# Will this change to a Trainium2 kernel pass its check?

The kernel runs 4 model parts in a row (moonenc, mixerb, ret350, qwenmoe) on the 8 cores of one Trainium2 chip. It is written with Tile and Bass and kept as a source tree under src/, which a build step joins into one file. The check builds it, runs it in the instruction-level simulator with the race detector on, and compares the outputs with a reference. The source before the change passes.

## The change

~~~diff
--- a/src/common/arena.py
+++ b/src/common/arena.py
@@ -5,7 +5,7 @@
 SMALL_MOONENC, SMALL_MIXERB, SMALL_RET350, SMALL_QWENMOE = 4608, 7168, 13824, 14336
 HAND = 19456
 WORK = 26752
-SPARE = WORK + 27 * 1024
+SPARE = WORK + 24192
 LAND = 60416
 LAND_MIXERB = LAND + 18944
 TABLES_RET350 = LAND + 22016
--- a/src/common/consts.py
+++ b/src/common/consts.py
@@ -9,11 +9,12 @@
         ("mv", [128, 8], F32),
     ]
 def build(nc, c):
+    nc.gpsimd.memset(c["minus_half"], -0.5)
     nc.gpsimd.memset(c["ones"], 1.0)
-    nc.gpsimd.memset(c["minus_half"], -0.5)
     nc.gpsimd.affine_select(
         c["ident"], c["ones"], pattern=[[-1, 128]], compare_op=ALU.is_equal, fill=0.0, base=0, channel_multiplier=1
     )
+def build_late(nc, c):
     nc.gpsimd.memset(c["pick"], 1.0)
     nc.gpsimd.affine_select(
         c["pick"], c["pick"], pattern=[[-1, 24], [0, 80]], compare_op=ALU.is_equal, fill=0.0, base=0, channel_multiplier=1
--- /dev/null
+++ b/src/common/warm.py
@@ -0,0 +1,8 @@
+def run(k, count, pair, half=1):
+    moving = k.c["ones"].unsqueeze(1).to_broadcast([128, 4, 128])
+    out = k.arena.bank(pair, half).rearrange("p (a b) -> p a b", a=4)
+    with k.tc.tile_critical(name="warm", done={(k.warm, 1): [k.c["ones"], k.arena.pairs[pair][:]]}):
+        for i in range(count):
+            mm = k.nc.tensor.matmul(out, k.c["ones"], moving, start=True, stop=True)
+        mm.then_inc(k.warm, 1)
+
--- a/src/mixerb/load.py
+++ b/src/mixerb/load.py
@@ -1,4 +1,4 @@
-from src.mixerb.config import OWN, TB, WIDTH
+from src.mixerb.config import OWN, WIDTH
 from src.moonenc.config import SEGMENTS
 def small(k, t):
     nc, ins = k.nc, k.ins
@@ -19,13 +19,14 @@
     for at, n, first in SEGMENTS:
         rows = ins["mixerb_w_tu0"][first : first + 8 * n, :].rearrange("(r t) f -> t r f", t=n)
         out.append((t["w_tu0"], t["w_tu0"][at : at + n], rows))
-    for at, n, first in SEGMENTS:
-        for b in range(TB):
-            cols = ins["mixerb_w_td0"][b * 128 : b * 128 + 128, first : first + 8 * n].rearrange("p (r t) -> p r t", t=n)
-            out.append((t["w_td0"], t["w_td0"][:, b, :, at : at + n], cols))
+    out.append((t["td_raw"], t["td_raw"], ins["mixerb_w_td0"].rearrange("(b p) n -> p b n", p=128)))
     out.append((t["w_c0up"], t["w_c0up"], ins["mixerb_w_c0up"].rearrange("(b p) n -> p b n", p=128)))
     return out
 def down(k, t):
     src = k.ins["mixerb_w_c0down"].rearrange("(b p) n -> p b n", p=128)
     return [(t["w_c0down"], t["w_c0down"][:, 6 * i : 6 * i + 6], src[:, 6 * i : 6 * i + 6]) for i in range(4)]
+def owner_order(k, t):
+    for at, n, first in SEGMENTS:
+        src = t["td_raw"][:, :, first : first + 8 * n].rearrange("p b (r t) -> p b r t", t=n)
+        k.nc.gpsimd.tensor_copy(t["w_td0"][:, :, :, at : at + n], src)
 
--- a/src/mixerb/plan.py
+++ b/src/mixerb/plan.py
@@ -35,6 +35,7 @@
     t = a.pack(arena.SMALL_MIXERB, arena.SMALL_RET350, SMALL)
     t |= a.pack(arena.HAND + 1664, arena.WORK, [("xm", [OWN, WIDTH], BF16), ("y1", [OWN, 1024], BF16)])
     t |= a.pack(arena.SLOT_C, arena.SLAB, WEIGHTS)
+    t |= a.pack(arena.SPARE + 5632, arena.LAND, [("td_raw", [128, TB, 8 * OWN], BF16)])
     t |= a.pack(arena.SLOT_A, arena.SLOT_B, [("w_c0down", [128, FB, WIDTH], BF16)])
     t |= a.pack(arena.WORK, arena.LAND, WORK)
     t |= a.pack(arena.LAND_MIXERB, arena.TABLES_RET350, LAND)
--- a/src/mixerb/run.py
+++ b/src/mixerb/run.py
@@ -3,6 +3,7 @@
 def prepare(k, t):
     k.nc.gpsimd.tensor_copy(t["gb32"][:, 0, :], t["g_c0"])
     k.nc.gpsimd.tensor_copy(t["gb32"][:, 1, :], t["b_c0"])
+    load.owner_order(k, t)
 def mix(k, t):
     rows.run(k, k.ticks[0], t)
     exchange.scatter(k, "rows", t["h_all"], t["hm"], "R p (S c) -> S p R c")
--- a/src/moonenc/load.py
+++ b/src/moonenc/load.py
@@ -1,9 +1,9 @@
 from concourse import bass
 from src.common.types import ALU
 from src.moonenc.config import HEAD, KB, SEGMENTS
-def tokens(k, engine, dst, name):
+def tokens(k, engine, pid, dst, name):
     for at, rows, first in SEGMENTS:
-        engine.dma_start(out=dst[at : at + rows, :], in_=k.ins[name][bass.ds(first + k.pid * rows, rows), :])
+        engine.dma_start(out=dst[at : at + rows, :], in_=k.ins[name][bass.ds(first + pid * rows, rows), :])
 def weights(k, w, i):
     out = []
     for n in ("w_k", "w_v", "w_q", "w_o", "w_up"):
@@ -24,7 +24,7 @@
         nc.vector.tensor_copy(c2[:, :, j], t["cos"])
     nc.vector.tensor_scalar(s2[:, :, 0], t["sin"], -1.0, None, op0=ALU.mult)
     nc.vector.tensor_copy(s2[:, :, 1], t["sin"])
-    nc.gpsimd.memset(t["qk"], 0.0)
-    nc.gpsimd.memset(t["qT"], 0.0)
-    nc.gpsimd.memset(t["v"].rearrange("p (h e) -> p h e", e=HEAD + 1)[:, :, HEAD], 1.0)
+    nc.vector.memset(t["qk"], 0.0)
+    nc.vector.memset(t["qT"], 0.0)
+    nc.vector.memset(t["v"].rearrange("p (h e) -> p h e", e=HEAD + 1)[:, :, HEAD], 1.0)
 
--- a/src/moonenc/normed.py
+++ b/src/moonenc/normed.py
@@ -1,18 +1,18 @@
 from src.common import norm, transposes
 from src.common.types import ALU
 from src.moonenc.config import EPS, KB, NB, OWN
-def run(k, s, t, gain):
+def run(k, s, t, x, gain):
     nc, a = k.nc, k.arena
     ps = a.bank16(0, 0)[0:KB, 0 : NB * OWN].rearrange("p (b t) -> p b t", t=OWN)
     done = {}
     with k.tc.tile_critical(name="normed", done=done):
-        norm.moments(k, s, [t["x"]], EPS, 0)
-        norm.apply(k, s, t["x"], t["h"], 1)
+        norm.moments(k, s, [x], EPS, 0)
+        norm.apply(k, s, x, t["h"], 1)
         nc.tensor.wait_ge(s.dve, 4)
         transposes.blocks(nc, ps, t["h"], k.c["ident"], KB).then_inc(s.pe, 1)
         nc.vector.wait_ge(s.pe, 1)
         nc.vector.tensor_tensor(t["hT"], ps, gain.unsqueeze(2).to_broadcast([KB, NB, OWN]), op=ALU.mult).then_inc(s.dve, 1)
-        done[s.dve, 5] = [t["x"], k.c["stats"], k.c["mv"], t["h"], t["hT"], t["gain"], a.pairs[0][:]]
+        done[s.dve, 5] = [x, k.c["stats"], k.c["mv"], t["h"], t["hT"], t["gain"], a.pairs[0][:]]
         done[s.pool, 1] = [k.c["mv"], k.c["minus_half"]]
         done[s.pe, 1] = [t["h"], k.c["ident"], a.pairs[0][:]]
 
--- a/src/moonenc/run.py
+++ b/src/moonenc/run.py
@@ -1,13 +1,19 @@
 from src.common import exchange
-from src.moonenc import attention, ffn, normed, output, qkv
-def project(k, t, w, i):
-    normed.run(k, k.ticks[0], t, t["gain"][:, 0, i, :])
+from src.moonenc import attention, ffn, load, normed, output, qkv
+def start(k, t):
+    normed.run(k, k.ticks[0], t, t["x16"], t["gain"][:, 0, 0, :])
+    load.tables(k, t)
+    k.nc.vector.tensor_copy(t["x"], t["x16"])
+def normed_rows(k, t, which, i):
+    normed.run(k, k.ticks[which], t, t["x"], t["gain"][:, which, i, :])
+def project(k, t, w):
     qkv.run(k, k.ticks[1], t, w)
+def send(k, t, w, i):
     exchange.gather(k, f"k{i}", w["k_all"], t["kT"], "R p f -> S p R f")
     exchange.gather(k, f"v{i}", w["v_all"], t["v"], "R (j i) e -> S (R i) j e", sizes={"i": 16})
 def finish(k, t, w, i, whole, to):
     attention.run(k, k.ticks[2], t, w)
     output.run(k, k.ticks[0], t, w)
-    normed.run(k, k.ticks[1], t, t["gain"][:, 1, i, :])
+    normed_rows(k, t, 1, i)
     ffn.run(k, k.ticks[2], t, w, i, whole, to)
 
--- a/src/ret350/load.py
+++ b/src/ret350/load.py
@@ -27,22 +27,20 @@
             at = bass.ds(half * 32 + 16 * u, 16)
             nc.vector.tensor_copy(dst[:, u], t[n + "_k"].rearrange("p (r g) -> p r g", g=64)[:, :, at])
     nc.vector.tensor_copy(t["ld"], t["ld16"])
-    nc.gpsimd.memset(t["foff"][:, 0:1], 0.0)
-    nc.gpsimd.memset(t["foff"][:, 1:2], 256.0)
-    off = t["foff"][:, bass.ds(half, 1)]
+    nc.gpsimd.iota(t["gap0"], pattern=[[16, 2], [32, 8], [1, 16]], base=0, channel_multiplier=0)
+    for g in range(4):
+        for f in range(2):
+            out = t["off0"][32 * g : 32 * g + 32, f, :]
+            nc.gpsimd.iota(out, pattern=[[-64, 4]], base=256 * f - 256 * (g % 2) - 32 * (g // 2), channel_multiplier=-1)
+    nc.vector.tensor_copy(t["gap1"], t["gap0"])
+    nc.vector.tensor_copy(t["off1"], t["off0"].rearrange("p f c -> p (f c)"))
+    nc.vector.tensor_copy(t["off"], t["off1"][:, bass.ds(half * 4, 4)])
     for c in range(4):
-        for g in range(4):
-            rows = slice(32 * g, 32 * g + 32)
-            for u in range(2):
-                out = t["gap0"][rows].rearrange("p (u r i) -> p u r i", u=2, i=16)[:, u]
-                first = 16 * u - 256 * (g % 2) - 32 * (g // 2) - 64 * c
-                nc.gpsimd.iota(out, pattern=[[32, 8], [1, 16]], base=first, channel_multiplier=-1)
-        fade = t["fade"][:, c, :]
-        nc.vector.tensor_copy(t["gap1"], t["gap0"])
+        fade, off = t["fade"][:, c, :], t["off"][:, c : c + 1]
         nc.vector.tensor_scalar(t["gap2"], t["gap1"], off, 0.0, op0=ALU.add, op1=ALU.max)
         nc.scalar.activation(fade, t["gap2"], ACT.Exp, scale=t["ld"])
-        nc.vector.tensor_scalar(t["gap2"], t["gap1"], off, 0.0, op0=ALU.add, op1=ALU.is_ge)
-        nc.vector.scalar_tensor_tensor(fade, t["gap2"], K_SCALE, fade, op0=ALU.mult, op1=ALU.mult)
+        nc.vector.tensor_scalar(t["gap3"], t["gap1"], off, 0.0, op0=ALU.add, op1=ALU.is_ge)
+        nc.vector.scalar_tensor_tensor(fade, t["gap3"], K_SCALE, fade, op0=ALU.mult, op1=ALU.mult)
     nc.gpsimd.memset(t["sel"], 0.0)
     by_row = k.c["ident"].rearrange("p (h f i) -> p f i h", h=4, f=2)
     with nc.allow_low_precision(reason="zeros and ones"):
--- a/src/ret350/plan.py
+++ b/src/ret350/plan.py
@@ -5,7 +5,9 @@
     ("rg16", [128, 2, NB], BF16),
     ("ld16", [128, 1], BF16),
     ("ld", [128, 1], F32),
-    ("foff", [128, 2], F32),
+    ("off0", [128, 2, 4], I32),
+    ("off1", [128, 8], F32),
+    ("off", [128, 4], F32),
     ("sel", [128, 2, OWN], BF16),
 ]
 SCRATCH = [
@@ -59,7 +61,8 @@
 def place(a):
     t = a.pack(arena.SMALL_RET350, arena.SMALL_QWENMOE, SMALL)
     t |= a.pack(arena.HAND + 5248, arena.WORK, [("y2", [OWN, WIDTH], BF16)])
-    t |= a.pack(arena.SPARE, arena.LAND, SCRATCH)
+    t |= a.pack(arena.SPARE, arena.SPARE + 5632, SCRATCH)
+    t["gap3"] = a.put("gap3", [128, Q], F32, arena.SPARE)
     t |= a.pack(arena.TABLES_RET350, arena.SLOT_A, TABLES)
     t |= a.pack(arena.SLOT_B, arena.SLOT_C, WEIGHTS)
     t |= a.pack(arena.SLOT_C, arena.SLAB, [("rw_up", [128, NB, FF], BF16)])
--- a/src/schedule.py
+++ b/src/schedule.py
@@ -1,4 +1,5 @@
-from src.common import arena, consts, exchange, stream, ticks
+from src.common import arena, consts, exchange, stream, ticks, warm
+from src.common.types import ACT
 from src.mixerb import load as mixerb_load
 from src.mixerb import plan as mixerb_plan
 from src.mixerb import run as mixerb
@@ -18,8 +19,7 @@
         self.tc, self.nc, self.ins, self.outs = tc, tc.nc, ins, outs
         self.arena = arena.Arena(self.nc)
         self.c = self.arena.pack(arena.CONST, arena.SMALL_MOONENC, consts.plan())
-        self.pid = self.nc.partition_id()
-        self.half = self.pid % 2
+        self.warm = tc.alloc_semaphore("warm")
         self.landed = {}
         self.ticks, self.ring = ticks.alloc(tc), stream.ring(tc)
         self.rows = exchange.rows_buffers(self.nc, {"y0": [80, 416], "y1": [80, 768], "y2": [64, 1024]})
@@ -35,23 +35,33 @@
         nc = k.nc
         l0, l1 = (moonenc_load.weights(k, w, i) for i, w in enumerate(layers))
         stream.issue(k, nc.scalar, l0[0:3], 0)
-        moonenc_load.tokens(k, nc.sync, me["x16"], "moonenc_x")
-        moonenc_load.tokens(k, nc.scalar, me["cos"], "moonenc_cos")
-        moonenc_load.tokens(k, nc.scalar, me["sin"], "moonenc_sin")
+        k.pid = nc.sync.partition_id()
+        moonenc_load.tokens(k, nc.sync, k.pid, me["x16"], "moonenc_x")
+        pid = nc.scalar.partition_id()
+        moonenc_load.tokens(k, nc.scalar, pid, me["cos"], "moonenc_cos")
+        moonenc_load.tokens(k, nc.scalar, pid, me["sin"], "moonenc_sin")
         moonenc_load.small(k, me)
         consts.build(nc, k.c)
-        moonenc_load.tables(k, me)
-        nc.vector.tensor_copy(me["x"], me["x16"])
-        moonenc.project(k, me, layers[0], 0)
+        nc.scalar.activation(k.c["minus_half"][:, 1:2], k.c["minus_half"][:, 0:1], ACT.Exp)
+        warm.run(k, 16, 3)
+        moonenc.start(k, me)
+        warm.run(k, 8, 3)
+        moonenc.project(k, me, layers[0])
+        moonenc.send(k, me, layers[0], 0)
+        consts.build_late(nc, k.c)
+        warm.run(k, 24, 3)
         stream.issue(k, nc.sync, l0[3:] + l1[0:3], 3, after="v0")
         mixerb_load.small(k, mx)
         ret350_load.small(k, rt)
         qwenmoe_load.small(k, qw)
         stream.issue(k, nc.sync, l1[3:], 9)
         moonenc.finish(k, me, layers[0], 0, me["x"], me["x"])
-        moonenc.project(k, me, layers[1], 1)
+        moonenc.normed_rows(k, me, 0, 1)
+        moonenc.project(k, me, layers[1])
+        moonenc.send(k, me, layers[1], 1)
         stream.issue(k, nc.sync, mixerb_load.weights(k, mx) + mixerb_load.down(k, mx)[0:3], 12, after="v1")
         mixerb.prepare(k, mx)
+        k.half = nc.vector.partition_id() % 2
         ret350_load.tables(k, rt)
         qwenmoe_load.tables(k, qw)
         moonenc.finish(k, me, layers[1], 1, mx["xm"], mx["xm"][:, 0:416])
@@ -61,10 +71,9 @@
         mixerb.mlp(k, mx)
         exchange.store_rows(k, "y0", mx["xm"][:, 0:416], k.outs[0])
         ret350.project(k, rt, mx["y1"])
-        stream.issue(k, nc.sync, ret350_load.weights(k, rt, ("w_up",)), 34, after="hr")
+        stream.issue(k, nc.sync, ret350_load.weights(k, rt, ("w_up", "w_down")), 34, after="hr")
         ret350.retain(k, rt)
-        stream.issue(k, nc.sync, ret350_load.weights(k, rt, ("w_down",)), 35, after="po")
-        stream.issue(k, nc.sync, qwenmoe_load.weights(k, qw), 36)
+        stream.issue(k, nc.sync, qwenmoe_load.weights(k, qw), 36, after="po")
         ret350.finish(k, rt, mx["y1"])
         exchange.store_rows(k, "y1", mx["y1"][:, 0:768], k.outs[1])
         qwenmoe_load.fold(k, qw)
~~~

## Review

The change moves SPARE, adds td_raw, gap3 and a warm matmul on arena banks. What do the slots, the pack and put functions and the banks in src/common/arena.py look like?

~~~text
$ cat -n src/common/arena.py | sed -n '1,80p'
1	import math
2	from src.common.types import BF16, BYTES, F32
3	SLAB = 207 * 1024
4	CONST = 0
5	SMALL_MOONENC, SMALL_MIXERB, SMALL_RET350, SMALL_QWENMOE = 4608, 7168, 13824, 14336
6	HAND = 19456
7	WORK = 26752
8	SPARE = WORK + 27 * 1024
9	LAND = 60416
10	LAND_MIXERB = LAND + 18944
11	TABLES_RET350 = LAND + 22016
12	SLOT_A = 90240
13	SLOT_B = SLOT_A + 37440
14	SLOT_C = SLOT_B + 37440
15	class Arena:
16	    def __init__(self, nc):
17	        self.nc = nc
18	        self.base = -(-nc.sbuf_base // 64) * 64
19	        nc.alloc_sbuf_tensor("slab", [128, (SLAB + 64) // 2], BF16)
20	        self.pairs = [nc.alloc_psum_tensor(f"pair{i}", [128, 1024], F32) for i in range(4)]
21	    def put(self, name, shape, dtype, offset):
22	        assert offset % 32 == 0, (name, offset)
23	        assert offset + math.prod(shape[1:]) * BYTES[dtype] <= SLAB, (name, offset)
24	        flat = self.nc.alloc_sbuf_tensor_at(
25	            name, [shape[0], math.prod(shape[1:])], dtype, offset=self.base + offset
26	        )
27	        return flat[:] if len(shape) == 2 else split(flat[:], shape[1:])
28	    def pack(self, base, limit, rows):
29	        out, at = {}, base
30	        for name, shape, dtype in rows:
31	            out[name] = self.put(name, shape, dtype, at)
32	            at += -(-math.prod(shape[1:]) * BYTES[dtype] // 32) * 32
33	        assert at <= limit, (base, at, limit)
34	        return out
35	    def bank(self, pair, half=None):
36	        t = self.pairs[pair]
37	        return split(t[:], [2, 512]) if half is None else t[:, half * 512 : half * 512 + 512]
38	    def bank16(self, pair, half):
39	        return self.bank(pair, half).bitcast(BF16)
40	def split(ap, dims):
41	    names = "abcdef"[: len(dims)]
42	    sizes = dict(zip(names, dims))
43	    return ap.rearrange(f"p ({' '.join(names)}) -> p {' '.join(names)}", **sizes)
~~~

The slots are fixed byte offsets: the new SPARE is 26752 + 24192 = 50944, and pack asserts only its own limit, so overlapping packs are not refused there. The change gives shapes in named sizes: td_raw is [128, TB, 8 * OWN]. The byte counts still need the numbers. Which values do TB and OWN have in the config files?

~~~text
$ grep -rnE '^[A-Z0-9_, ]+ = ' src
src/qwenmoe/config.py:1:TOKENS = 256
src/qwenmoe/config.py:2:WIDTH = 2048
src/qwenmoe/config.py:3:HALF_WIDTH = 1024
src/qwenmoe/config.py:4:OWN = 32
src/qwenmoe/config.py:5:HEADS = 2
src/qwenmoe/config.py:6:HEAD = 128
src/qwenmoe/config.py:7:ROT = 64
src/qwenmoe/config.py:8:COLS = 256
src/qwenmoe/config.py:9:NB = 8
src/qwenmoe/config.py:10:EPS = 1e-06
src/qwenmoe/config.py:11:SCALE = 0.088388348
src/qwenmoe/config.py:12:MASK = -(2.0**100)
src/qwenmoe/config.py:13:_ALL = ("core_a", "core_b", "hbm")
src/qwenmoe/config.py:14:SPLIT = {"qwenmoe_" + n: (None, _ALL) for n in ("w_q", "w_k", "w_v", "w_o")}
src/qwenmoe/plan.py:4:SMALL = [
src/qwenmoe/plan.py:17:WEIGHTS = [
src/qwenmoe/plan.py:23:FOLD = [
src/qwenmoe/plan.py:29:WORK = [
src/qwenmoe/plan.py:50:LAND = [
src/mixerb/config.py:1:TOKENS = 640
src/mixerb/config.py:2:WIDTH = 768
src/mixerb/config.py:3:FIRST = 416
src/mixerb/config.py:4:OWN = 80
src/mixerb/config.py:5:CH = 96
src/mixerb/config.py:6:TF = 384
src/mixerb/config.py:7:TB = 3
src/mixerb/config.py:8:FF = 3072
src/mixerb/config.py:9:FB = 24
src/mixerb/config.py:10:NB = 6
src/mixerb/config.py:11:EPS = 1e-06
src/mixerb/config.py:12:GROUPS = [(0, 6), (6, 12), (12, 18), (18, 24)]
src/mixerb/config.py:13:SPLIT = {}
src/mixerb/plan.py:4:SMALL = [
src/mixerb/plan.py:15:WEIGHTS = [
src/mixerb/plan.py:20:WORK = [
src/mixerb/plan.py:30:LAND = [
src/ret350/config.py:1:TOKENS = 512
src/ret350/config.py:2:WIDTH = 1024
src/ret350/config.py:3:FIRST = 768
src/ret350/config.py:4:OWN = 64
(115 lines in all)
~~~

With TB = 3 and OWN = 80, td_raw takes 3 x 640 x 2 = 3840 bytes, so 56576 to 60416, exactly up to LAND. Which tiles does src/moonenc/plan.py hold in WORK, up to SPARE?

~~~text
$ cat -n src/moonenc/plan.py | sed -n '1,70p'
1	from src.common import arena
2	from src.common.types import BF16, F32
3	from src.moonenc.config import CHUNKS, FB, FF, HEAD, HEADS, KB, NB, OWN, PAIRS, ROT, WIDTH
4	WEIGHTS = [
5	    ("w_q", [KB, NB, WIDTH], BF16),
6	    ("w_k", [KB, NB, WIDTH], BF16),
7	    ("w_v", [KB, NB, WIDTH], BF16),
8	    ("w_o", [KB, NB, WIDTH], BF16),
9	    ("w_up", [KB, NB, FF], BF16),
10	    ("w_down", [128, FB, WIDTH], BF16),
11	]
12	SMALL = [
13	    ("cos", [OWN, ROT // 2], BF16),
14	    ("sin", [OWN, ROT // 2], BF16),
15	    ("turn_c", [OWN, ROT], F32),
16	    ("turn_s", [OWN, ROT], F32),
17	    ("gain", [KB, 2, 2, NB], BF16),
18	    ("b_up", [FB, 2, 128], BF16),
19	    ("b_down", [1, 2, WIDTH], BF16),
20	]
21	HAND = [
22	    ("x", [OWN, WIDTH], F32),
23	]
24	WORK = [
25	    ("x16", [OWN, WIDTH], BF16),
26	    ("h", [OWN, WIDTH], BF16),
27	    ("hT", [KB, NB, OWN], BF16),
28	    ("qk", [OWN, 2, HEADS, 64], BF16),
29	    ("t1", [OWN, HEADS, ROT], F32),
30	    ("t2", [OWN, HEADS, ROT], F32),
31	    ("qT", [128, PAIRS, 2 * OWN], BF16),
32	    ("kT", [128, PAIRS * OWN], BF16),
33	    ("v", [OWN, HEADS * (HEAD + 1)], BF16),
34	    ("keys", [128, CHUNKS, PAIRS, 128], BF16),
35	    ("nmax", [128, 8], F32),
36	    ("diag", [128, 5, 128], BF16),
37	    ("pT", [128, CHUNKS, HEADS * OWN], BF16),
38	    ("rsum", [OWN, HEADS], F32),
39	    ("hid", [128, FB, OWN], BF16),
40	]
41	LAND = [
42	    ("k_all", [128, 8, PAIRS * OWN], BF16),
43	    ("v_all", [128, CHUNKS, HEADS * (HEAD + 1)], BF16),
44	]
45	def place(a):
46	    t = a.pack(arena.SMALL_MOONENC, arena.SMALL_MIXERB, SMALL)
47	    t |= a.pack(arena.HAND, arena.WORK, HAND)
48	    t |= a.pack(arena.WORK, arena.SPARE, WORK)
49	    layers = []
50	    for i, slot in enumerate((arena.SLOT_A, arena.SLOT_B)):
51	        w = a.pack(slot, slot + 37440, [(f"{n}{i}", s, d) for n, s, d in WEIGHTS])
52	        land = a.pack(arena.LAND + i * 9472, arena.LAND_MIXERB, [(f"{n}{i}", s, d) for n, s, d in LAND])
53	        layers.append({n[:-1]: ap for n, ap in (w | land).items()})
54	    return t, layers
~~~

The plan lines fix which tiles moonenc holds, but their byte sizes need numbers that the earlier list cut off. Which values do the constants in src/moonenc/config.py have, KB, NB and OWN among them?

~~~text
$ grep -rnE . src/moonenc/config.py
1:LAYERS = 2
2:TOKENS = 640
3:WIDTH = 416
4:HEADS = 8
5:HEAD = 52
6:ROT = 32
7:FF = 1664
8:EPS = 1e-05
9:SCALE = 0.138675049
10:OWN = 80
11:KB = 104
12:NB = 4
13:FB = 13
14:PAIRS = 4
15:CHUNKS = 5
16:SEGMENTS = [(0, 32, 128), (32, 32, 384), (64, 16, 0)]
17:SPLIT = {}
~~~

Sizes are now known: moonenc WORK sums to 24128 bytes, under 24192. Open hazards include pid or half registers and minus_half column 1. The schedule change makes k.pid a register of nc.sync and k.half one of nc.vector. Which lines over the whole of src/ use pid, half or the partition id?

~~~text
$ grep -rnE '\bpid\b|k\.half|partition_id|\bhalf \*' src
src/qwenmoe/output.py:5:    at = bass.ds((k.pid % 4) * COLS, COLS)
src/mixerb/channels.py:47:            cols = slice(half * 384, half * 384 + 384)
src/schedule.py:21:        self.pid = self.nc.partition_id()
src/schedule.py:22:        self.half = self.pid % 2
src/ret350/mix.py:39:                    lhs, rhs = t["mT"][:, j, u * 128 : u * 128 + 128], t["rw_o"][:, j, half * 512 : half * 512 + 512]
src/ret350/head.py:64:        at = bass.ds(k.half * 32 + 16 * u, 16)
src/ret350/ffn.py:11:            x = y1[0:OWN, half * 512 : half * 512 + 512]
src/ret350/ffn.py:15:                part = t["po_all"][:, u * 1024 + half * 512 : u * 1024 + half * 512 + 512]
src/ret350/ffn.py:27:            hr = t["hr"][:, half * 512 : half * 512 + 512]
src/ret350/ffn.py:44:            cols = slice(half * 512, half * 512 + 512)
src/ret350/load.py:16:    half = k.half
src/ret350/load.py:24:        src = t[n + "_k"].rearrange("p (r g) -> p r g", g=64)[:, :, bass.ds(half * 32, 32)]
src/ret350/load.py:27:            at = bass.ds(half * 32 + 16 * u, 16)
src/common/arena.py:37:        return split(t[:], [2, 512]) if half is None else t[:, half * 512 : half * 512 + 512]
src/moonenc/load.py:6:        engine.dma_start(out=dst[at : at + rows, :], in_=k.ins[name][bass.ds(first + k.pid * rows, rows), :])
src/moonenc/qkv.py:42:            nc.vector.tensor_copy(t["qT"][rows, :, half * OWN : half * OWN + OWN], qflip[rows]).then_inc(s.dve, 1)
~~~

The register hazard stays. On which engine does src/qwenmoe/output.py use k.pid at line 5?

~~~text
$ cat -n src/qwenmoe/output.py | sed -n '1,60p'
1	from concourse import bass
2	from src.common.types import ALU
3	from src.qwenmoe.config import COLS, HEADS
4	def residual(k, t, rows):
5	    at = bass.ds((k.pid % 4) * COLS, COLS)
6	    for u in range(2):
7	        k.nc.sync.dma_start(out=t["res"][:, u, :], in_=rows[4 * u : 4 * u + 4, 32:64, at])
8	def run(k, s, t):
9	    nc, a = k.nc, k.arena
10	    done = {}
11	    with k.tc.tile_critical(name="qwen_output", done=done):
12	        for h in range(HEADS):
13	            for u in range(2):
14	                ps = a.bank(0, u)[:, 0:COLS]
15	                for r in range(8):
16	                    lhs = t[f"mix{h}_all"][:, r, u * 128 : u * 128 + 128]
17	                    mm = nc.tensor.matmul(ps, lhs, t["qw_o"][:, HEADS * r + h, :], start=h == 0 and r == 0, stop=h == 1 and r == 7)
18	                if h == 1:
19	                    mm.then_inc(s.pe, 1)
20	        for u in range(2):
21	            nc.vector.wait_ge(s.pe, 1 + u)
22	            y = t["y3"][:, u * COLS : u * COLS + COLS]
23	            nc.vector.tensor_tensor(y, a.bank(0, u)[:, 0:COLS], t["res"][:, u, :], op=ALU.add).then_inc(s.dve, 1)
24	        done[s.pe, 2] = [t["mix0_all"], t["mix1_all"], t["qw_o"], a.pairs[0][:]]
25	        done[s.dve, 2] = [t["y3"], t["res"], a.pairs[0][:]]
~~~

The other register is k.half, which the change sets from nc.vector. On which engine does src/ret350/head.py use it at line 64?

~~~text
$ cat -n src/ret350/head.py | sed -n '1,75p'
1	from concourse import bass
2	from src.common.types import ACT, ALU
3	from src.ret350.config import NB, OWN, Q, TOKENS, V
4	def run(k, s, t):
5	    nc, a = k.nc, k.arena
6	    kps, qps = a.bank(1), a.bank(2)
7	    vps = [a.bank(3, 0), a.bank(3, 1), a.bank(0, 0), a.bank(0, 1)]
8	    done = {}
9	    with k.tc.tile_critical(name="ret_project", done=done):
10	        spread(k, s, t)
11	        for b in range(NB):
12	            nc.tensor.wait_ge(s.dve, b + 1)
13	            for j in range(2):
14	                mm = nc.tensor.matmul(kps[:, j, :], parity(t["rw_k"], j)[:, b], t["hk"][:, b, :], start=b == 0, stop=b == NB - 1)
15	        mm.then_inc(s.pe, 1)
16	        nc.tensor.wait_ge(s.dve, 10)
17	        for j in range(2):
18	            for b in range(NB):
19	                mm = nc.tensor.matmul(qps[:, j, 0:Q], parity(t["rw_q"], j)[:, b], t["hq"][:, b, :], start=b == 0, stop=b == NB - 1)
20	        mm.then_inc(s.pe, 1)
21	        for c, ps in enumerate(vps):
22	            for b in range(NB):
23	                lhs = t["hk"][:, b, c * 128 : c * 128 + 128]
24	                mm = nc.tensor.matmul(ps, lhs, t["rw_v"][:, b, :], start=b == 0, stop=b == NB - 1)
25	            mm.then_inc(s.pe, 1)
26	            nc.scalar.wait_ge(s.pe, 3 + c)
27	            nc.scalar.copy(t["vv"][:, c, :], ps).then_inc(s.act, 1)
28	        turn(nc, s, t, kps, t["k2"], "k", TOKENS, 1, 10)
29	        turn(nc, s, t, qps, t["q2"], "q", Q, 2, 16)
30	        nc.tensor.wait_ge(s.dve, 22)
31	        for c in range(4):
32	            ps = kps[:, c // 2, (c % 2) * Q : (c % 2) * Q + Q]
33	            for j in range(2):
34	                lhs = t["k2"][:, j, c * 128 : c * 128 + 128]
35	                mm = nc.tensor.matmul(ps, lhs, t["q2"][:, j, :], start=c % 2 == 0 and j == 0, stop=j == 1, skip_group_check=True)
36	            if c % 2 == 1:
37	                mm.then_inc(s.pe, 1)
38	        for u in range(2):
39	            for b in range(NB):
40	                lhs = t["hq"][:, b, u * 128 : u * 128 + 128]
41	                mm = nc.tensor.matmul(qps[:, u, :], lhs, t["rw_g"][:, b, :], start=b == 0, stop=b == NB - 1)
42	            mm.then_inc(s.pe, 1)
43	        for half in range(2):
44	            nc.vector.wait_ge(s.pe, 7 + half)
45	            out = t["rp"][:, 2 * half : 2 * half + 2, :].rearrange("p c q -> p (c q)")
46	            fade = t["fade"][:, 2 * half : 2 * half + 2, :].rearrange("p c q -> p (c q)")
47	            nc.vector.tensor_tensor(out, kps[:, half, :], fade, op=ALU.mult).then_inc(s.dve, 1)
48	        for u in range(2):
49	            nc.scalar.wait_ge(s.pe, 9 + u)
50	            nc.scalar.activation(t["th"][:, u, :], qps[:, u, :], ACT.Tanh, scale=0.5).then_inc(s.act, 1)
51	            nc.vector.wait_ge(s.act, 5 + u)
52	            nc.vector.scalar_tensor_tensor(t["sg"][:, u, :], t["th"][:, u, :], 1.0, qps[:, u, :], op0=ALU.add, op1=ALU.mult).then_inc(s.dve, 1)
53	        done[s.act, 6] = [t["vv"], t["th"], *(p[:] for p in a.pairs)]
54	        done[s.pe, 10] = [*(t[n] for n in ("rw_k", "rw_q", "rw_v", "rw_g", "hk", "hq", "k2", "q2")), *(p[:] for p in a.pairs)]
55	        tables = ("cos_k", "sin_k", "cos_q", "sin_q", "fade")
56	        done[s.dve, 26] = [*(t[n] for n in ("hr_all", "hk", "hq", "k2", "q2", "ta", "tb", "rp", "sg", "th", *tables)), *(p[:] for p in a.pairs)]
57	def spread(k, s, t):
58	    nc = k.nc
59	    src = t["hr_all"].rearrange("p r (b g) -> p b r g", b=NB)
60	    for b in range(NB):
61	        nc.vector.tensor_copy(t["hk"][:, b].rearrange("p (r g) -> p r g", g=OWN), src[:, b]).then_inc(s.dve, 1)
62	    dst = t["hq"].rearrange("p b (u r i) -> p u b r i", u=2, i=16)
63	    for u in range(2):
64	        at = bass.ds(k.half * 32 + 16 * u, 16)
65	        nc.vector.tensor_copy(dst[:, u], src[:, :, :, at]).then_inc(s.dve, 1)
66	def parity(w, j):
67	    return w.rearrange("p b (n two) -> p b two n", two=2)[:, :, j, :]
68	def turn(nc, s, t, ps, out, which, n, pe, dve):
69	    c, sn = t["cos_" + which], t["sin_" + which]
70	    ta, tb = t["ta"][:, 0:n], t["tb"][:, 0:n]
71	    nc.vector.wait_ge(s.pe, pe)
72	    for j, last in ((0, ALU.subtract), (1, ALU.add)):
73	        nc.vector.wait_ge(s.dve, dve + 3 * j)
74	        nc.vector.tensor_tensor(ta, ps[:, j, 0:n], c, op=ALU.mult).then_inc(s.dve, 1)
75	        nc.vector.tensor_tensor(tb, ps[:, 1 - j, 0:n], sn, op=ALU.mult).then_inc(s.dve, 1)
~~~

The registers in output.py and head.py are covered. Which engine does each line of src/ret350/load.py use that takes the half offset?

~~~text
$ cat -n src/ret350/load.py | sed -n '1,60p'
1	from concourse import bass
2	from src.common.types import ACT, ALU, AX
3	from src.ret350.config import HALF, K_SCALE, Q
4	def small(k, t):
5	    nc, ins = k.nc, k.ins
6	    with nc.allow_non_contiguous_dma(reason="columns, once"):
7	        for j, n in enumerate(("g_a", "g_m")):
8	            nc.sync.dma_start(out=t["rg16"][:, j, :], in_=ins["ret350_" + n].rearrange("(b p) -> p b", p=128))
9	        nc.sync.dma_start(out=t["ld16"], in_=ins["ret350_log_decay"].rearrange("(o n) -> o n", o=1).to_broadcast([128, 1]))
10	    for j, n in enumerate(("cos", "sin")):
11	        nc.sync.dma_start(out=t["trig"][:, j], in_=ins["ret350_" + n].rearrange("(c p) n -> p c n", p=128))
12	def weights(k, t, names):
13	    return [(t["r" + n], t["r" + n], k.ins["ret350_" + n].rearrange("(b p) n -> p b n", p=128)) for n in names]
14	def tables(k, t):
15	    nc, a = k.nc, k.arena
16	    half = k.half
17	    for j, n in enumerate(("cos", "sin")):
18	        ps = a.bank16(0, j)[:, 0:512]
19	        for c in range(4):
20	            nc.tensor.transpose(ps[:, c * 128 : c * 128 + 128], t["trig"][:, j, c, :], k.c["ident"])
21	        dst = t[n + "_k"].rearrange("p (r f t) -> p f r t", f=2, t=32)
22	        for f in range(2):
23	            nc.vector.tensor_copy(dst[:, f], ps.rearrange("p (f r t) -> p f r t", f=2, t=32)[:, f])
24	        src = t[n + "_k"].rearrange("p (r g) -> p r g", g=64)[:, :, bass.ds(half * 32, 32)]
25	        dst = t[n + "_q"].rearrange("p (u r i) -> p u r i", u=2, i=16)
26	        for u in range(2):
27	            at = bass.ds(half * 32 + 16 * u, 16)
28	            nc.vector.tensor_copy(dst[:, u], t[n + "_k"].rearrange("p (r g) -> p r g", g=64)[:, :, at])
29	    nc.vector.tensor_copy(t["ld"], t["ld16"])
30	    nc.gpsimd.memset(t["foff"][:, 0:1], 0.0)
31	    nc.gpsimd.memset(t["foff"][:, 1:2], 256.0)
32	    off = t["foff"][:, bass.ds(half, 1)]
33	    for c in range(4):
34	        for g in range(4):
35	            rows = slice(32 * g, 32 * g + 32)
36	            for u in range(2):
37	                out = t["gap0"][rows].rearrange("p (u r i) -> p u r i", u=2, i=16)[:, u]
38	                first = 16 * u - 256 * (g % 2) - 32 * (g // 2) - 64 * c
39	                nc.gpsimd.iota(out, pattern=[[32, 8], [1, 16]], base=first, channel_multiplier=-1)
40	        fade = t["fade"][:, c, :]
41	        nc.vector.tensor_copy(t["gap1"], t["gap0"])
42	        nc.vector.tensor_scalar(t["gap2"], t["gap1"], off, 0.0, op0=ALU.add, op1=ALU.max)
43	        nc.scalar.activation(fade, t["gap2"], ACT.Exp, scale=t["ld"])
44	        nc.vector.tensor_scalar(t["gap2"], t["gap1"], off, 0.0, op0=ALU.add, op1=ALU.is_ge)
45	        nc.vector.scalar_tensor_tensor(fade, t["gap2"], K_SCALE, fade, op0=ALU.mult, op1=ALU.mult)
46	    nc.gpsimd.memset(t["sel"], 0.0)
47	    by_row = k.c["ident"].rearrange("p (h f i) -> p f i h", h=4, f=2)
48	    with nc.allow_low_precision(reason="zeros and ones"):
49	        for u in range(2):
50	            out = t["sel"][:, u].rearrange("p (f u i) -> p u f i", f=2, u=2)[:, u]
51	            nc.vector.tensor_reduce(out, by_row, axis=AX.X, op=ALU.add)
~~~

k.pid is used on nc.sync in output.py and k.half on nc.vector in head.py and load.py, so the registers fit. The activation into minus_half[:, 1:2] needs the shape of that tile. Which shapes and types do minus_half and the other constants have in src/common/consts.py, and in which order are they built?

~~~text
$ grep -rnE . src/common/consts.py
1:from src.common.types import ALU, BF16, F32
2:def plan():
3:    return [
4:        ("ident", [128, 128], BF16),
5:        ("ones", [128, 128], BF16),
6:        ("minus_half", [128, 8], F32),
7:        ("pick", [24, 24, 80], BF16),
8:        ("stats", [128, 24], F32),
9:        ("mv", [128, 8], F32),
10:    ]
11:def build(nc, c):
12:    nc.gpsimd.memset(c["ones"], 1.0)
13:    nc.gpsimd.memset(c["minus_half"], -0.5)
14:    nc.gpsimd.affine_select(
15:        c["ident"], c["ones"], pattern=[[-1, 128]], compare_op=ALU.is_equal, fill=0.0, base=0, channel_multiplier=1
16:    )
17:    nc.gpsimd.memset(c["pick"], 1.0)
18:    nc.gpsimd.affine_select(
19:        c["pick"], c["pick"], pattern=[[-1, 24], [0, 80]], compare_op=ALU.is_equal, fill=0.0, base=0, channel_multiplier=1
20:    )
~~~

The readers of minus_half in src/ are in the norm code. Which columns of minus_half does src/common/norm.py read?

~~~text
$ grep -rnE . src/common/norm.py
1:from src.common.types import ALU
2:def moments(k, s, parts, eps, dve):
3:    nc, n, rows = k.nc, len(parts), rows_of(parts[0])
4:    stats, mv = k.c["stats"][rows], k.c["mv"][rows]
5:    for i, part in enumerate(parts):
6:        nc.vector.bn_stats(stats[:, 6 * i : 6 * i + 6], part).then_inc(s.dve, 1)
7:    nc.vector.wait_ge(s.dve, dve + n)
8:    nc.vector.bn_aggr(mv[:, 0:2], stats[:, 0 : 6 * n]).then_inc(s.dve, 1)
9:    nc.vector.wait_ge(s.dve, dve + n + 1)
10:    nc.vector.tensor_scalar(mv[:, 2:3], mv[:, 1:2], eps, None, op0=ALU.add).then_inc(s.dve, 1)
11:    nc.gpsimd.wait_ge(s.dve, dve + n + 2)
12:    power(k, s, mv[:, 3:4], mv[:, 2:3])
13:def apply(k, s, x, h, pool):
14:    mv = k.c["mv"][rows_of(x)]
15:    k.nc.vector.wait_ge(s.pool, pool)
16:    k.nc.vector.tensor_scalar(h, x, mv[:, 0:1], mv[:, 3:4], op0=ALU.subtract, op1=ALU.mult).then_inc(s.dve, 1)
17:def power(k, s, out, x):
18:    half = k.c["minus_half"][rows_of(x), 0 : x.shape[1]]
19:    k.nc.gpsimd.tensor_tensor(out, x, half, op=ALU.pow).then_inc(s.pool, 1)
20:def rows_of(x):
21:    return slice(x.start_partition(), x.start_partition() + x.shape[0])
~~~

norm.py line 18 reads minus_half columns 0 to x.shape[1], and the activation writes column 1. Which calls of power over src/ pass more than one column?

~~~text
$ grep -rnE 'power\(|minus_half|moments\(|ALU\.pow' src
src/qwenmoe/rows.py:15:        norm.power(k, s, ss[:, 2:3], ss[:, 1:2])
src/qwenmoe/rows.py:23:        done[s.pool, 1] = [t["qss"], k.c["minus_half"]]
src/mixerb/rows.py:10:        norm.moments(k, s, [xm[:, 0:FIRST], xm[:, 0 : WIDTH - FIRST]], EPS, 1)
src/mixerb/rows.py:18:        done[s.pool, 1] = [k.c["mv"], k.c["minus_half"]]
src/mixerb/channels.py:12:        norm.moments(k, s, [x2[:, 0:384], x2[:, 384:768]], EPS, 1)
src/mixerb/channels.py:27:        done[s.pool, 1] = [k.c["mv"], k.c["minus_half"]]
src/ret350/mix.py:25:        norm.power(k, s, by_u[:, 3, :], by_u[:, 2, :])
src/ret350/mix.py:51:        done[s.pool, 1] = [mv, k.c["minus_half"]]
src/ret350/rows.py:15:        norm.power(k, s, ss[:, 3:4], ss[:, 2:3])
src/ret350/rows.py:21:        done[s.pool, 1] = [ss, k.c["minus_half"]]
src/ret350/ffn.py:24:        norm.power(k, s, ss[:, 3:4], ss[:, 2:3])
src/ret350/ffn.py:52:        done[s.pool, 1] = [ss, k.c["minus_half"]]
src/common/norm.py:2:def moments(k, s, parts, eps, dve):
src/common/norm.py:12:    power(k, s, mv[:, 3:4], mv[:, 2:3])
src/common/norm.py:17:def power(k, s, out, x):
src/common/norm.py:18:    half = k.c["minus_half"][rows_of(x), 0 : x.shape[1]]
src/common/norm.py:19:    k.nc.gpsimd.tensor_tensor(out, x, half, op=ALU.pow).then_inc(s.pool, 1)
src/common/consts.py:6:        ("minus_half", [128, 8], F32),
src/common/consts.py:13:    nc.gpsimd.memset(c["minus_half"], -0.5)
src/moonenc/normed.py:9:        norm.moments(k, s, [t["x"]], EPS, 0)
src/moonenc/normed.py:16:        done[s.pool, 1] = [k.c["mv"], k.c["minus_half"]]
~~~

Column counts are one everywhere except src/ret350/mix.py line 25, which passes slices of by_u without a visible width. If by_u has a second index of two, column 1 with exp(-0.5) becomes an exponent. What is the shape of by_u there, and what follows from the power?

~~~text
$ cat -n src/ret350/mix.py | sed -n '1,58p'
1	from src.common import norm, transposes
2	from src.common.types import ACT, ALU
3	from src.ret350.config import EPS_LN, WIDTH
4	def run(k, s, t):
5	    nc, a = k.nc, k.arena
6	    mix = a.bank(3)
7	    outs = [a.bank(1), a.bank(2)]
8	    mv = k.c["mv"]
9	    done = {}
10	    with k.tc.tile_critical(name="ret_mix", done=done):
11	        for u in range(2):
12	            for c in range(4):
13	                mm = nc.tensor.matmul(mix[:, u, :], t["rp"][:, c, u * 128 : u * 128 + 128], t["vv"][:, c, :], start=c == 0, stop=c == 3)
14	            mm.then_inc(s.pe, 1)
15	        for u in range(2):
16	            nc.vector.wait_ge(s.pe, 1 + u)
17	            nc.vector.bn_stats(k.c["stats"][:, 6 * u : 6 * u + 6], mix[:, u, :]).then_inc(s.dve, 1)
18	        for u in range(2):
19	            nc.vector.wait_ge(s.dve, 1 + u)
20	            nc.vector.bn_aggr(mv[:, 4 * u : 4 * u + 2], k.c["stats"][:, 6 * u : 6 * u + 6]).then_inc(s.dve, 1)
21	        by_u = mv.rearrange("p (u f) -> p f u", f=4)
22	        nc.vector.wait_ge(s.dve, 4)
23	        nc.vector.tensor_scalar(by_u[:, 2, :], by_u[:, 1, :], EPS_LN, 4.0, op0=ALU.add, op1=ALU.mult).then_inc(s.dve, 1)
24	        nc.gpsimd.wait_ge(s.dve, 5)
25	        norm.power(k, s, by_u[:, 3, :], by_u[:, 2, :])
26	        for u in range(2):
27	            mean = mv[:, 4 * u : 4 * u + 1]
28	            nc.vector.scalar_tensor_tensor(t["m"][:, u, :], mix[:, u, :], mean, t["sg"][:, u, :], op0=ALU.subtract, op1=ALU.mult).then_inc(s.dve, 1)
29	        for u in range(2):
30	            ps = a.bank16(0, u)[:, 0:512].rearrange("p (j q) -> p j q", q=128)
31	            nc.tensor.wait_ge(s.dve, 6 + u)
32	            transposes.blocks(nc, ps, t["m"][:, u, :], k.c["ident"], 128).then_inc(s.pe, 1)
33	            nc.vector.wait_ge(s.pe, 3 + u)
34	            nc.vector.tensor_copy(t["mT"][:, :, u * 128 : u * 128 + 128], ps).then_inc(s.dve, 1)
35	        for u in range(2):
36	            nc.tensor.wait_ge(s.dve, 8 + u)
37	            for half in range(2):
38	                for j in range(4):
39	                    lhs, rhs = t["mT"][:, j, u * 128 : u * 128 + 128], t["rw_o"][:, j, half * 512 : half * 512 + 512]
40	                    mm = nc.tensor.matmul(outs[u][:, half, :], lhs, rhs, start=j == 0, stop=j == 3)
41	            mm.then_inc(s.pe, 1)
42	        for u in range(2):
43	            po = t["po"].rearrange("p (u h n) -> p u h n", u=2, h=2)[:, u]
44	            scale = mv[:, 4 * u + 3 : 4 * u + 4]
45	            nc.scalar.wait_ge(s.pe, 5 + u)
46	            nc.scalar.wait_ge(s.pool, 1)
47	            nc.scalar.activation(po[:, 0], outs[u][:, 0, :], ACT.Copy, scale=scale).then_inc(s.act, 1)
48	            nc.vector.wait_ge(s.pe, 5 + u)
49	            nc.vector.wait_ge(s.pool, 1)
50	            nc.vector.tensor_scalar(po[:, 1], outs[u][:, 1, :], scale, None, op0=ALU.mult).then_inc(s.dve, 1)
51	        done[s.pool, 1] = [mv, k.c["minus_half"]]
52	        done[s.act, 2] = [t["po"], mv, a.pairs[1][:], a.pairs[2][:]]
53	        done[s.pe, 6] = [t["rp"], t["vv"], t["m"], t["mT"], t["rw_o"], k.c["ident"], *(p[:] for p in a.pairs)]
54	        done[s.dve, 11] = [k.c["stats"], mv, t["m"], t["sg"], t["mT"], t["po"], *(p[:] for p in a.pairs)]
~~~

by_u is [128, 4, 2], so line 25 reads minus_half columns 0 and 1 and heads into wrong scales for u = 1; the grep showed one memset of the tile and no restore. Whether a three-row iota pattern is accepted and which rule holds for the repeated matmuls in warm are not settled. Does the check report a mismatch in values?

## Verdict

1. The change adds an Exp on the scalar engine that reads minus_half column 0 and writes column 1. Before, consts.py line 13 filled all 8 columns with -0.5.
2. norm.py line 18 takes minus_half columns 0 to x.shape[1] as exponents. In ret350/mix.py lines 21 to 25 by_u is [128, 4, 2], so columns 0 and 1 are read. The grep over src/ shows no other memset of minus_half. Column 1 is then exp(-0.5), about 0.607, and the scale for u = 1 (lines 44 to 50) is a positive power of the variance instead of an inverse square root. Tile orders the write and the read, so this is no race.
3. Memory: moonenc WORK takes 24128 of 24192 bytes. td_raw takes 3840 bytes at 56576 and ends at LAND.
4. Registers: k.pid is used on nc.sync (output.py line 7), k.half on nc.vector (head.py line 65, ret350/load.py lines 24 to 28).
5. Still open: iota with three pattern rows, and repeated matmuls in warm. Both are likely harmless. Wrong values weigh most.

Forecast: wrong values.

## The check

~~~text
tile_stack_moonenc_mixerb_ret350_qwenmoe.py: 43 modules, 1481 lines
Relative error of output 0 in the simulator: 4.083e-03
Relative error of output 1 in the simulator: 4.950e-03
Relative error of output 2 in the simulator: 2.109e+03
Relative error of output 3 in the simulator: 2.368e+03
E   AssertionError: relative error 2.108846e+03 > 2e-2 in output 2
E   assert 2108.8460973313713 < 0.02
1 failed
~~~

## Finding the cause

The check reports wrong values: outputs 0 and 1 pass at 4.083e-03 and 4.950e-03, outputs 2 and 3 fail at 2.109e+03 and 2.368e+03. That agrees with a fault beginning in ret350. Does giving the Exp its own tile bring all outputs under 2e-2?

The assertion names output 2, relative error 2.108846e+03 against 2e-2; output 3, computed from y2, fails too. The line of the change in src/schedule.py that runs nc.scalar.activation with ACT.Exp reads minus_half[:, 0:1] and writes minus_half[:, 1:2], so column 1 holds exp(-0.5) instead of -0.5 from then on. norm.py line 18 takes minus_half[:, 0 : x.shape[1]] as exponents. src/ret350/mix.py line 25 passes slices of by_u that are two columns wide, so its second column, u = 1, is raised to about +0.607. Lines 44 to 50 scale po with that result. The other calls of norm.power are one column wide, which leaves outputs 0 and 1 correct.

~~~diff
--- a/src/common/consts.py
+++ b/src/common/consts.py
@@ -7,6 +7,7 @@
         ("pick", [24, 24, 80], BF16),
         ("stats", [128, 24], F32),
         ("mv", [128, 8], F32),
+        ("exp_out", [128, 1], F32),
     ]
 def build(nc, c):
     nc.gpsimd.memset(c["minus_half"], -0.5)
--- a/src/schedule.py
+++ b/src/schedule.py
@@ -42,7 +42,7 @@
         moonenc_load.tokens(k, nc.scalar, pid, me["sin"], "moonenc_sin")
         moonenc_load.small(k, me)
         consts.build(nc, k.c)
-        nc.scalar.activation(k.c["minus_half"][:, 1:2], k.c["minus_half"][:, 0:1], ACT.Exp)
+        nc.scalar.activation(k.c["exp_out"], k.c["minus_half"][:, 0:1], ACT.Exp)
         warm.run(k, 16, 3)
         moonenc.start(k, me)
         warm.run(k, 8, 3)
~~~

The check should pass. The early Exp stays and writes a tile of its own at bytes 4512 to 4516, below the limit of 4608, so both exponent columns in ret350/mix.py stay -0.5 and outputs 2 and 3 likely fall under 2e-2.

~~~text
tile_stack_moonenc_mixerb_ret350_qwenmoe.py: 43 modules, 1482 lines
Relative error of output 0 in the simulator: 4.083e-03
Relative error of output 1 in the simulator: 4.950e-03
Relative error of output 2 in the simulator: 7.362e-03
Relative error of output 3 in the simulator: 8.137e-03
1 passed
~~~

The fix was run again with one part left out at a time (lines of the changed kernel):
- src/common/consts.py:10: needed; without it: E   KeyError: 'exp_out'
- src/schedule.py:45: needed; without it: E   AssertionError: relative error 2.108846e+03 > 2e-2 in output 2

## Why

The change added an Exp activation in src/schedule.py that reads column 0 of the constant tile minus_half and writes column 1. src/common/norm.py line 18 takes as many columns of that tile as its input has, as exponents, and src/ret350/mix.py line 25 passes an input two columns wide. The second column, u = 1, was therefore raised to exp(-0.5) instead of -0.5, and lines 44 to 50 scaled po with the result. Outputs 0 and 1 stayed below 2e-2, while output 2 came to 2.109e+03 and output 3 to 2.368e+03. With the Exp written to exp_out, all four passed; leaving out that schedule.py edit alone brought 2.108846e+03 back in output 2.

In these runs, the kernel passed where both exponent columns that mix.py reads held -0.5, and failed where an activation had overwritten the second.

Read before the verdict: src/common/arena.py:1-80, src/moonenc/plan.py:1-70, src/qwenmoe/output.py:1-60, src/ret350/head.py:1-75, src/ret350/load.py:1-60, src/ret350/mix.py:1-58.
